# Will this change to a Trainium2 kernel pass its check?

The kernel runs 3 model parts in a row (vith, stable3, phimoe) on the 8 cores of one Trainium2 chip. It is written with Tile and Bass and kept as a source tree under src/, which a build step joins into one file. The check builds it, runs it in the instruction-level simulator with the race detector on, and compares the outputs with a reference. The source before the change passes.

## The change

~~~diff
--- a/src/common/norm.py
+++ b/src/common/norm.py
@@ -1,4 +1,4 @@
-from src.common.types import EPS, OP
+from src.common.types import FN, OP
 def part(k, n, x, rows, width, quarters):
     w = width // 4
     for i in quarters:
@@ -23,4 +23,14 @@
     mv = k.t.mv[rows, n % 3]
     k.dve.wait_ge(k.s.n_rs, n + 1)
     k.dve.tensor_scalar(out, x, mv[:, 0:1], mv[:, 2:3], OP.subtract, OP.mult).then_inc(k.s.n_xn, 1)
+def shift(k, n):
+    s, mv = k.s, k.t.mv[:, n % 3]
+    k.pool.tensor_scalar(mv[:, 5:6], mv[:, 0:1], -1.0, None, OP.mult).then_inc(s.n_sh, 1)
+    k.pool.wait_ge(s.n_rs, n + 1)
+    k.pool.wait_ge(s.n_sh, 1)
+    k.pool.tensor_tensor(mv[:, 4:5], mv[:, 5:6], mv[:, 2:3], OP.mult).then_inc(s.n_sh, 1)
+def center_act(k, n, x, rows, out):
+    mv = k.t.mv[rows, n % 3]
+    k.act.wait_ge(k.s.n_sh, 2)
+    k.act.activation(out, x, FN.Identity, scale=mv[:, 2:3], bias=mv[:, 4:5]).then_inc(k.s.n_xn, 1)
 
--- a/src/common/sems.py
+++ b/src/common/sems.py
@@ -4,7 +4,7 @@
     "mark_v", "mark_f", "mark_s",
     "cst", "cst_d",
     "colf", "wsc", "wsv", "wup",
-    "n_st", "n_ag", "n_sd", "n_rs", "n_xn",
+    "n_st", "n_ag", "n_sd", "n_rs", "n_sh", "n_xn",
     "rv",
     "cb_a", "cb_d",
     "rp",
--- a/src/phimoe/finish.py
+++ b/src/phimoe/finish.py
@@ -1,8 +1,7 @@
 from src.common.exchange import GAIN, push, to_first
 from src.common.types import OP
 from src.phimoe.config import ROWS
-def send_input(k, after_a):
-    k.pool.wait_ge(k.s.a_free, after_a)
+def send_input(k):
     for h in range(2):
         dst, src = k.t.res[:, :, h * 128 : h * 128 + 128], k.t.y1[ROWS, h * 1024 : h * 1024 + 1024]
         push(k, dst, src, k.s.r_res, k.s.t_y, rearrange="R (i p) (S n) -> S (R p) i n", sizes={"i": 2, "S": 8})
--- a/src/phimoe/load.py
+++ b/src/phimoe/load.py
@@ -1,6 +1,6 @@
 import concourse.bass as bass
 from src.common.exchange import GAIN, PAIR_GAIN, SENT
-from src.common.stream import load
+from src.common.stream import N, load
 from src.phimoe import experts
 from src.phimoe.config import PIECES
 from src.phimoe.plan import FIRST, MIDDLE, MIDDLE_B
@@ -47,6 +47,8 @@
     for i, arrived in enumerate((k.s.r_h, k.s.r_h1)):
         k.sp.wait_ge(arrived, PAIR_GAIN)
         load(k, f"hall{i}", t.hall[:, i], k.hall[:, i, :], window=8)
+    for n in (N["hall0"], N["hall1"]):
+        k.sp.wait_ge(k.s.ld[n % 16], 16 * (n // 16 + 1))
     for h in range(2):
         cols = slice(h * 1024, h * 1024 + 1024)
         load(k, f"dn02{h}", t.w_dn_a1[:, 0, cols], w[0, 256:384, cols], window=8)
--- a/src/phimoe/norm.py
+++ b/src/phimoe/norm.py
@@ -1,15 +1,16 @@
 from src.common import norm
 from src.common.exchange import SENT, push
 from src.phimoe.config import ROWS
-def part(k, n, after_a, quarters):
-    k.dve.wait_ge(k.s.a_free, after_a)
+def part(k, n, quarters):
     return norm.part(k, n, k.t.y1[ROWS, :2048], ROWS, 2048, quarters)
 def root(k, n, after_a):
-    norm.root(k, n, ROWS, part(k, n, after_a, range(2, 4)))
+    k.dve.wait_ge(k.s.a_free, after_a)
+    norm.root(k, n, ROWS, part(k, n, range(2, 4)))
+    norm.shift(k, n)
 def send(k, n):
     for sem in (k.s.t_p1, k.s.t_p2):
-        k.dve.wait_ge(sem, 2 * SENT)
-    norm.center(k, n, k.t.y1[ROWS, :2048], ROWS, k.t.h[ROWS, :])
+        k.act.wait_ge(sem, 2 * SENT)
+    norm.center_act(k, n, k.t.y1[ROWS, :2048], ROWS, k.t.h[ROWS, :])
     k.pool.wait_ge(k.s.n_xn, n + 1)
     for i, recv in enumerate((k.s.r_h, k.s.r_h1)):
         push(k, k.hall[:, i, :], k.t.h[32 + 16 * i : 48 + 16 * i, :], recv, k.s.t_h, repeat="R p n -> S (R p) n")
--- a/src/stable3/finish.py
+++ b/src/stable3/finish.py
@@ -1,21 +1,23 @@
 from src.common.exchange import GAIN, credit, to_first
 from src.common.fold import chunk, sums
 from src.stable3.out_proj import arrived
-def fold_rows(k, h, a):
-    s, T, pe, act, rows, slot = k.s, k.t, k.pe, k.act, slice(32, 64), k.pa[a % 2]
+def fold_rows(k, h, n):
+    s, T, pe, rows = k.s, k.t, k.pe, slice(32, 64)
+    eng, copy, free, full, ring = ((k.dve, k.dve.tensor_copy, s.d_free, s.d_full, k.pd), (k.act, k.act.copy, s.a_free, s.a_full, k.pa))[h]
+    slot = ring[n % 2]
     for i in range(2):
         pe.wait_ge(arrived(k, i)[h], GAIN)
-    pe.wait_ge(s.a_free, max(a - 1, 0))
+    pe.wait_ge(free, max(n - 1, 0))
     sums(k, slot, T.inbox3, 1280 * h, 320, last=False)
     for c in range(4):
         op = pe.matmul(slot[chunk(c), 0, :320], T.eye[:96, rows], T.y0[:, 320 * c : 320 * c + 320], start=False, stop=True)
-    op.then_inc(s.a_full, 1)
-    act.wait_ge(s.a_full, a + 1)
+    op.then_inc(full, 1)
+    eng.wait_ge(full, n + 1)
     for c in range(4):
         lo = 1280 * h + 320 * c
-        op = act.copy(T.y1[rows, lo : lo + 320], slot[chunk(c), 0, :320])
-    op.then_inc(s.a_free, 1)
-    return a + 1
+        op = copy(T.y1[rows, lo : lo + 320], slot[chunk(c), 0, :320])
+    op.then_inc(free, 1)
+    return n + 1
 def fold_tile(k, i, a):
     s, T, pe, act, slot = k.s, k.t, k.pe, k.act, k.pa[a % 2]
     pe.wait_ge(s.a_free, max(a - 1, 0))
@@ -29,11 +31,11 @@
     act.wait_ge(s.a_full, a + 1)
     act.copy(T.y1b[:, i], slot[:, :, :320]).then_inc(s.a_free, 1)
     return a + 1
-def give_credit(k, after_a):
+def give_credit(k, after_a, after_d):
     k.pool.wait_ge(k.s.a_free, after_a)
+    k.pool.wait_ge(k.s.d_free, after_d)
     credit(k, k.s.cr2)
-def send_rows(k, y1, after_a):
-    k.pool.wait_ge(k.s.a_free, after_a)
+def send_rows(k, y1):
     dst = y1[:, :].rearrange("(i r p) n -> r i p n", i=2, r=8)
     for rank, send in to_first(k):
         send(dst[rank], k.t.y1[32:64, :], k.s.r_y10, k.s.t_y)
--- a/src/stable3/order.py
+++ b/src/stable3/order.py
@@ -63,8 +63,8 @@
     a, d = also("last", a, d)
     for c in range(4):
         a, d = chunk(k, u, c, a, d, flipped, c % 2)
-    if t == 0:
-        qkv.order_tokens(k, 1)
+        if t == 0 and c == 1:
+            qkv.order_tokens(k, 1)
     return a, d
 def first(k, a, d, y0):
     def second_rows(a, d):
@@ -76,30 +76,32 @@
     def third_rows(a, d):
         return a, vith_order.fold(k, 2, d)
     phimoe_load.middle_b(k)
-    a, d = pair(k, 0, a, d, v=second_rows, scores=second_columns, last=third_rows)
+    a, d = pair(k, 0, a, d, v=second_rows, weights=second_columns, last=third_rows)
     phimoe_load.late_b(k, d)
     phimoe_load.late_a0(k)
     vith_finish.send_rows(k, y0, (2, 0), d)
     return a, d
 def second(k, a, d, y1):
     rows = []
-    def fold(a, d):
-        a = finish.fold_rows(k, len(rows), a)
+    def fold_low(a, d):
+        d = finish.fold_rows(k, 0, d)
+        k.dve.wait_ge(k.s.d_free, d)
+        phimoe_norm.part(k, 9, range(2))
+        return a, d
+    def fold_high(a, d):
+        a = finish.fold_rows(k, 1, a)
         rows.append(a)
-        if len(rows) == 1:
-            phimoe_norm.part(k, 9, a, range(2))
-        else:
-            finish.give_credit(k, a)
-            phimoe_finish.send_input(k, a)
-            finish.send_rows(k, y1, a)
+        finish.give_credit(k, a, d)
+        phimoe_finish.send_input(k)
+        finish.send_rows(k, y1)
         return a, d
     def norm(a, d):
-        phimoe_norm.root(k, 9, rows[1])
+        phimoe_norm.root(k, 9, rows[0])
         return a, d
     def send(a, d):
         phimoe_norm.send(k, 9)
         return a, d
     def backs(a, d):
         return a, route.backs(k, d)
-    return pair(k, 2, a, d, v=fold, qk=fold, weights=norm, maxima=send, last=backs)
+    return pair(k, 2, a, d, v=fold_low, qk=fold_high, weights=norm, maxima=send, last=backs)
 
~~~

## Review

The change moves fold_rows halves to two engines, shifts norm work to Pool and Activation, and adds n_sh. Nothing has been read yet. What order of calls does src/stable3/order.py set around pair, first and second?

~~~text
$ cat -n src/stable3/order.py | sed -n '1,80p'
1	from src.common import warm
2	from src.common.exchange import SENT
3	from src.common.types import FN
4	from src.phimoe import finish as phimoe_finish
5	from src.phimoe import load as phimoe_load
6	from src.phimoe import norm as phimoe_norm
7	from src.phimoe import route
8	from src.stable3 import attend, finish, out_proj, qkv
9	from src.vith import finish as vith_finish
10	from src.vith import order as vith_order
11	def chunk(k, i, c, a, d, held, ring):
12	    n = out_proj.project(k, i, c, (a, d)[ring], held, ring)
13	    a, d = (a, n) if ring else (n, d)
14	    if c % 2:
15	        out_proj.send(k, i, c // 2, a, d)
16	    return a, d
17	def scores(k, i, a, d, cols):
18	    for b in range(2):
19	        d = attend.row_max(k, i, b, d, cols)
20	    return d
21	def weights(k, i, a, lifted):
22	    for b in range(2):
23	        a = attend.weights(k, i, b, a, lifted)
24	    return a
25	def pair(k, t, a, d, **extra):
26	    u = t + 1
27	    def also(place, a, d):
28	        return extra[place](a, d) if place in extra else (a, d)
29	    a = rows = qkv.project(k, "qk", t, a)
30	    qkv.rotate(k, t, rows)
31	    d = qkv.project(k, "v", t, d, by=k.dve)
32	    a, d = also("v", a, d)
33	    qkv.project(k, "qk", u, a + 1, range(5))
34	    cols = qkv.columns(k, t, a)
35	    if t == 0:
36	        warm.table(k, FN.Exp)
37	    a = rows = qkv.project(k, "qk", u, a + 1, range(5, 10))
38	    a, d = also("qk", a, d)
39	    qkv.rotate(k, u, rows)
40	    d = scored = scores(k, t, a, d, cols)
41	    a, d = also("scores", a, d)
42	    a = qkv.project(k, "v", u, a)
43	    if t == 2:
44	        phimoe_load.late(k, a)
45	    a = cols = qkv.columns(k, u, a)
46	    d = lifted = attend.lift_tile(k, t, d, scored)
47	    a = weighed = weights(k, t, a, lifted)
48	    a, d = also("weights", a, d)
49	    d = attend.row_max(k, u, 0, d, cols)
50	    a, d = also("maxima", a, d)
51	    d = scored = attend.row_max(k, u, 1, d, cols)
52	    d = mixed = attend.values(k, t, d, weighed)
53	    d = lifted = attend.lift_tile(k, u, d, scored)
54	    a = flipped = out_proj.flip_mix(k, t, a, mixed)
55	    if t == 0:
56	        k.act.wait_ge(k.s.t_p0, 2 * SENT)
57	    a = weighed = weights(k, u, a, lifted)
58	    for c, ring in enumerate((1, 0, 1)):
59	        a, d = chunk(k, t, c, a, d, flipped, ring)
60	    d = mixed = attend.values(k, u, d, weighed)
61	    a, d = chunk(k, t, 3, a, d, flipped, 0)
62	    a = flipped = out_proj.flip_mix(k, u, a, mixed)
63	    a, d = also("last", a, d)
64	    for c in range(4):
65	        a, d = chunk(k, u, c, a, d, flipped, c % 2)
66	    if t == 0:
67	        qkv.order_tokens(k, 1)
68	    return a, d
69	def first(k, a, d, y0):
70	    def second_rows(a, d):
71	        d = vith_order.fold(k, 1, d)
72	        vith_finish.norm_group(k, 8, 1, d)
73	        return a, d
74	    def second_columns(a, d):
75	        return a, vith_finish.flip_group(k, 8, 1, d)
76	    def third_rows(a, d):
77	        return a, vith_order.fold(k, 2, d)
78	    phimoe_load.middle_b(k)
79	    a, d = pair(k, 0, a, d, v=second_rows, scores=second_columns, last=third_rows)
80	    phimoe_load.late_b(k, d)
~~~

Lines 25 to 68 showed the order in pair: project, v hook, qk hook, scores, weights, maxima, last, then order_tokens. Line 79 shows second_columns in the scores place before the change. What do qkv.project, rotate, columns and order_tokens wait for and increment, and on which engines?

~~~text
$ cat -n src/stable3/qkv.py | sed -n '1,80p'
1	from src.common.exchange import GAIN
2	from src.common.flip import blocks
3	from src.common.stream import N
4	from src.common.types import I32, ONE, OP
5	from src.stable3.config import HEADS, KT
6	def order_tokens(k, g):
7	    s, T = k.s, k.t
8	    k.pool.wait_ge((s.r_n1, s.r_n2)[g], GAIN)
9	    for t in range(2 * g, 2 * g + 2):
10	        src = T.alln[:, g, :, :, t % 2 * 16 : t % 2 * 16 + 16].rearrange("p r j q -> p j r q")
11	        k.pool.tensor_copy(T.hn[:, :, t * 128 : t * 128 + 128].rearrange("p j (r q) -> p j r q", r=8), src).then_inc(s.hn, 1)
12	def prepare(k, after_a):
13	    T, pool = k.t, k.pool
14	    pool.memset(T.mix3[:, :, 320:], 0.0)
15	    for n in ("cos", "sin"):
16	        pool.wait_ge(k.s.ld[N[n] % 16], 16 * (N[n] // 16 + 1))
17	    for h in range(2):
18	        half = slice(h * 10, h * 10 + 10)
19	        pool.tensor_copy(T.cs[:, :, half], T.angles[:, 0])
20	        pool.tensor_scalar(T.sn[:, :, half], T.angles[:, 1], 2.0 * h - 1.0, None, OP.mult)
21	    pool.wait_ge(k.s.a_full, after_a)
22	    pool.memset(T.v3[:, :, :, 80:81], 1.0)
23	    pool.memset(T.qk3[:, :, :HEADS, 80:82].bitcast(I32), 0)
24	    pool.memset(T.qk3[:, :, HEADS:, 80:82].bitcast(I32), ONE)
25	    pool.memset(T.qk3[:, :, :, 82:].bitcast(I32), 0).then_inc(k.s.cst_d, 1)
26	def project(k, part, t, n, js=range(KT), by=None):
27	    s, T, pe, act = k.s, k.t, k.pe, by or k.act
28	    free, full, ring = (s.d_free, s.d_full, k.pd) if by else (s.a_free, s.a_full, k.pa)
29	    slot, parts = ring[n % 2], {"qk": (0, 1), "v": (2,)}[part]
30	    if js[0] == 0:
31	        pe.wait_ge(s.hn, t + 1)
32	        pe.wait_ge(s.cb_d, 10)
33	        pe.wait_ge(free, max(n - 1, 0))
34	    for j in js:
35	        tokens = T.hn[:, j, t * 128 : t * 128 + 128]
36	        for u, x in enumerate(parts):
37	            pe.matmul(slot[:, u, :320], tokens, T.w3[:, j, x], start=j == 0, stop=False)
38	    if js[-1] < KT - 1:
39	        return n
40	    for u, x in enumerate(parts):
41	        op = pe.matmul(slot[:, u, :320], T.rows4[:], T.row3[:, :, x * 160 : x * 160 + 160], start=False, stop=True)
42	    op.then_inc(full, 1)
43	    act.wait_ge(s.cst_d, 3)
44	    act.wait_ge(full, n + 1)
45	    heads = slot[:, : len(parts), :320].rearrange("p s (h e) -> p s h e", e=80)
46	    if part == "v":
47	        (act.tensor_copy if by else act.copy)(T.v3[:, t, :, :80], heads[:, 0]).then_inc(free, 1)
48	    else:
49	        act.wait_ge(s.rp, 2 * max(t - 1, 0))
50	        rot, rest = (x.rearrange("p (s h) e -> p s h e", s=2) for x in (T.rot[:, t % 2], T.qk3[:, t]))
51	        act.copy(rot, heads[:, :, :, :20])
52	        act.copy(rest[:, :, :, 20:80], heads[:, :, :, 20:]).then_inc(s.a_free, 1)
53	    return n + 1
54	def rotate(k, t, after_a):
55	    s, T, dve = k.s, k.t, k.dve
56	    cs, sn = (x[:, t, :].unsqueeze(1).to_broadcast([128, 8, 20]) for x in (T.cs, T.sn))
57	    rot, turn = T.rot[:, t % 2], T.turn
58	    dve.wait_ge(s.cst_d, 3)
59	    dve.wait_ge(s.a_free, after_a)
60	    dve.wait_ge(s.rp, 2 * t)
61	    dve.tensor_tensor(turn[:, 0], rot, cs, OP.mult)
62	    dve.tensor_tensor(turn[:, 1, :, :10], rot[:, :, 10:], sn[:, :, :10], OP.mult)
63	    dve.tensor_tensor(turn[:, 1, :, 10:], rot[:, :, :10], sn[:, :, 10:], OP.mult).then_inc(s.rp, 1)
64	    dve.wait_ge(s.rp, 2 * t + 1)
65	    dve.tensor_tensor(T.qk3[:, t, :, :20], turn[:, 0], turn[:, 1], OP.add).then_inc(s.rp, 1)
66	def columns(k, t, a):
67	    s, T = k.s, k.t
68	    out = blocks(k.pa[a % 2], 8, 128)
69	    k.pe.wait_ge(s.rp, 2 * t + 2)
70	    k.pe.wait_ge(s.a_free, max(a - 1, 0))
71	    for i in range(8):
72	        op = k.pe.transpose(out[:, i, :], T.qk3[:, t, i, :], T.eye[:])
73	    op.then_inc(s.a_full, 1)
74	    k.act.wait_ge(s.a_full, a + 1)
75	    k.act.copy(T.qkT3[:, :, t * 128 : t * 128 + 128], out).then_inc(s.a_free, 1)
76	    return a + 1
~~~

qkv.py lines 6 to 11 showed order_tokens on Pool waiting for r_n1 or r_n2 and incrementing hn, and project lines 28 to 44 the ring waits. What do common/norm.py part, root and center wait for, and what counts do they raise?

~~~text
$ cat -n src/common/norm.py | sed -n '1,40p'
1	from src.common.types import EPS, OP
2	def part(k, n, x, rows, width, quarters):
3	    w = width // 4
4	    for i in quarters:
5	        op = k.dve.bn_stats(k.t.st[rows, n % 3, i, :], x[:, i * w : (i + 1) * w])
6	    return op
7	def whole(k, n, x, rows):
8	    for i, cols in enumerate((slice(0, 512), slice(512, 1024), slice(1024, 1280))):
9	        op = k.dve.bn_stats(k.t.st[rows, n % 3, i, :], x[:, cols])
10	    return op
11	def root(k, n, rows, last, pieces=4):
12	    s, dve = k.s, k.dve
13	    st, mv = k.t.st[rows, n % 3, :pieces], k.t.mv[rows, n % 3]
14	    last.then_inc(s.n_st, 1)
15	    dve.wait_ge(s.n_st, n + 1)
16	    dve.bn_aggr(mv[:, 0:2], st[:]).then_inc(s.n_ag, 1)
17	    k.pool.wait_ge(s.n_ag, n + 1)
18	    mv = k.t.mv[:, n % 3]
19	    k.pool.tensor_tensor(mv[:, 3:4], mv[:, 1:2], k.t.eps[:, 0:1], OP.add).then_inc(s.n_sd, 1)
20	    k.pool.wait_ge(s.n_sd, n + 1)
21	    k.pool.tensor_tensor(mv[:, 2:3], mv[:, 3:4], k.t.eps[:, 1:2], OP.pow).then_inc(s.n_rs, 1)
22	def center(k, n, x, rows, out):
23	    mv = k.t.mv[rows, n % 3]
24	    k.dve.wait_ge(k.s.n_rs, n + 1)
25	    k.dve.tensor_scalar(out, x, mv[:, 0:1], mv[:, 2:3], OP.subtract, OP.mult).then_inc(k.s.n_xn, 1)
~~~

common/norm.py lines 11 to 25 showed n_ag, n_sd, n_rs raised in order with thresholds n+1. Where in src/ do the names y1, mv, n_xn, n_rs and t_p1 or t_p2 appear, as writers, readers or waits?

~~~text
$ grep -rnE '\by1\b|\.mv\b|n_xn|n_rs|"mv"|t_p1|t_p2' src
src/stable3/order.py:84:def second(k, a, d, y1):
src/stable3/order.py:94:            finish.send_rows(k, y1, a)
src/stable3/plan.py:22:    "y1": (178816, (64, 2560), BF, 7, 9),
src/stable3/finish.py:16:        op = act.copy(T.y1[rows, lo : lo + 320], slot[chunk(c), 0, :320])
src/stable3/finish.py:35:def send_rows(k, y1, after_a):
src/stable3/finish.py:37:    dst = y1[:, :].rearrange("(i r p) n -> r i p n", i=2, r=8)
src/stable3/finish.py:39:        send(dst[rank], k.t.y1[32:64, :], k.s.r_y10, k.s.t_y)
src/stable3/finish.py:40:def send_tile(k, i, y1, after_a):
src/stable3/finish.py:42:    dst = y1[i][:, :].rearrange("(r p) (h c n) -> r c p h n", r=8, h=2, c=4)
src/schedule.py:10:    vith_sends = (s.t_mix, 2), (s.t_h20, 1), (s.t_h2, 3), (s.t_n, 2), (s.t_p0, 2), (s.t_p1, 2), (s.t_p2, 2)
src/schedule.py:24:    y1 = [nc.dram_tensor(f"y1_{g}", [n, 2560], BF) for g, n in enumerate((256, 128, 128))]
src/schedule.py:41:    done = {(s.r_y10, TO_FIRST): [y1[0][:, :]]}
src/schedule.py:43:        a, d = stable3.second(k, a, d, y1[0])
src/schedule.py:45:    store_group(k, outs[1], 0, y1[0], 2)
src/schedule.py:47:    done |= {(s.r_y11, TO_FIRST): [y1[1][:, :]], (s.r_y12, TO_FIRST): [y1[2][:, :]]}
src/schedule.py:48:    done |= {(s.t_m, 2 * SENT): [y1[1][:, :]]}
src/schedule.py:50:        a, d = phimoe.first_pass(k, a, d, y1[1:])
src/schedule.py:55:        store_rows(k, outs[1][256 + 128 * i : 384 + 128 * i, :], y1[1 + i], 2)
src/common/norm.py:13:    st, mv = k.t.st[rows, n % 3, :pieces], k.t.mv[rows, n % 3]
src/common/norm.py:18:    mv = k.t.mv[:, n % 3]
src/common/norm.py:21:    k.pool.tensor_tensor(mv[:, 2:3], mv[:, 3:4], k.t.eps[:, 1:2], OP.pow).then_inc(s.n_rs, 1)
src/common/norm.py:23:    mv = k.t.mv[rows, n % 3]
src/common/norm.py:24:    k.dve.wait_ge(k.s.n_rs, n + 1)
src/common/norm.py:25:    k.dve.tensor_scalar(out, x, mv[:, 0:1], mv[:, 2:3], OP.subtract, OP.mult).then_inc(k.s.n_xn, 1)
src/common/warm.py:12:    k.act.activation(k.t.mv[:, 0, 7:8], k.t.eps[:, 0:1], fn)
src/common/sections.py:13:        "eye low lowT sel eps st mv rcp y0 row3 rows4 w3 hn w_o3 cs sn P3a0 P3a1 P3b0 P3b1 part3 y1 qkT3 qk3 v3 mix3 inbox3 "
src/common/consts.py:15:    "mv": (2208, (128, 3, 8), F32, 0, 8),
src/common/sems.py:7:    "n_st", "n_ag", "n_sd", "n_rs", "n_xn",
src/common/sems.py:19:    "t_p0", "t_p1", "t_p2", "t_q0", "t_q1", "t_m",
src/vith/norm2.py:18:    pool.wait_ge(s.n_xn, n + 1)
src/vith/norm2.py:22:    pe.wait_ge(s.n_xn, n + 1)
src/vith/norm2.py:36:    k.pool.wait_ge(s.n_xn, n + 1)
src/vith/mlp.py:10:    return ((k.t.part0[:], k.s.t_p0), (k.t.part1[:], k.s.t_p1), (k.t.part2[:], k.s.t_p2))[m % 3]
src/vith/finish.py:36:    k.pe.wait_ge(s.n_xn, n + 1)
src/vith/out_proj.py:10:    pool.wait_ge(s.n_xn, 6)
src/vith/embed.py:20:    pe.wait_ge(s.n_xn, t + 1)
src/phimoe/norm.py:6:    return norm.part(k, n, k.t.y1[ROWS, :2048], ROWS, 2048, quarters)
src/phimoe/norm.py:10:    for sem in (k.s.t_p1, k.s.t_p2):
src/phimoe/norm.py:12:    norm.center(k, n, k.t.y1[ROWS, :2048], ROWS, k.t.h[ROWS, :])
src/phimoe/norm.py:13:    k.pool.wait_ge(k.s.n_xn, n + 1)
(42 lines in all)
~~~

The grep showed the writers of y1. Hazards named: bytes of h, the DVE wait on t_p1 and t_p2 that moves to Activation, the d ring counts, Pool blocking on r_n2. What does attend.py do with the d ring?

~~~text
$ cat -n src/stable3/attend.py | sed -n '1,80p'
1	from src.common.flip import blocks
2	from src.common.softmax import exp_scores, lift, multiply, neg_max, weigh
3	from src.common.types import AX
4	from src.stable3.config import HEADS
5	def tile(x, h, i):
6	    return x[:, h, i * 128 : i * 128 + 128]
7	def weights_of(k, i, b):
8	    T = k.t
9	    return ((T.P3a0, T.P3a1), (T.P3b0, T.P3b1))[i % 2][b]
10	def row_max(k, i, b, d, after_a):
11	    T, ps, n = k.t, k.pd[d % 2], (i + 1) * 128
12	    k.pe.wait_ge(k.s.a_free, after_a)
13	    pieces = []
14	    for x in range(2):
15	        h = 2 * b + x
16	        pieces.append((ps[:, x, :n], tile(T.qkT3, h, i), T.qkT3[:, HEADS + h, :n], True, False))
17	        pieces.append((ps[:, x, n - 128 : n], T.eye[:], T.low[:], False, True))
18	    return neg_max(k, d, pieces, ps[:, :, :n], T.qk3[:, i, 2 * b : 2 * b + 2, 80], AX.X)
19	def lift_tile(k, i, d, scored):
20	    T, flat = k.t, blocks(k.pd[d % 2], 4, 128)
21	    return lift(k, d, max(scored, d - 1), flat, [T.qk3[:, i, h, :] for h in range(HEADS)], flat, T.qkT3[:, :HEADS, i * 128 : i * 128 + 128])
22	def weights(k, i, b, a, after_d):
23	    T, ps, n = k.t, k.pa[a % 2], (i + 1) * 128
24	    k.pe.wait_ge(k.s.d_free, after_d)
25	    pieces = []
26	    for x in range(2):
27	        h = 2 * b + x
28	        for j in range(i + 1):
29	            pieces.append((ps[:, x, j * 128 : j * 128 + 128], tile(T.qkT3, HEADS + h, j), tile(T.qkT3, h, i), True, j < i))
30	        pieces.append((ps[:, x, n - 128 : n], T.eye[:], T.lowT[:], False, True))
31	    return exp_scores(k, a, pieces, [(weights_of(k, i, b)[:, :, :n], ps[:, :, :n])])
32	def values(k, i, d, after_a):
33	    s, T, pe = k.s, k.t, k.pe
34	    sums = k.pd[d % 2][:, 0, :324].rearrange("p (h e) -> p h e", e=81)
35	    pe.wait_ge(s.a_free, after_a)
36	    pe.wait_ge(s.d_free, max(d - 1, 0))
37	    pieces = [(sums[:, h, :], tile(weights_of(k, i, h // 2), h % 2, j), T.v3[:, j, h, :], j == 0, j == i) for h in range(HEADS) for j in range(i + 1)]
38	    multiply(k, pieces).then_inc(s.d_full, 1)
39	    return weigh(k, d, 4 + i, sums, 4, T.mix3[:, i, :320].rearrange("p (h e) -> p h e", e=80))
~~~

attend.py lines 19 to 31 showed the count max(scored, d - 1) that lift_tile hands to lift, and the d_free wait of weights on PE; the memory map is open. Where does src/stable3/plan.py place y1 and the other tiles, and in which sections do they live?

~~~text
$ cat -n src/stable3/plan.py | sed -n '1,60p'
1	from src.common.types import BF, F32
2	TENSORS = {
3	    "row3": (9856, (128, 2, 480), BF, 2, 7),
4	    "bcol": (11776, (128, 20, 32), BF, 0, 2),
5	    "cs": (15616, (128, 4, 20), BF, 0, 7),
6	    "sn": (15776, (128, 4, 20), BF, 0, 7),
7	    "angles": (15936, (128, 2, 4, 10), BF, 0, 7),
8	    "raw3": (101376, (128, 3, 2, 10, 320), BF, 0, 3),
9	    "w3": (31744, (128, 10, 3, 320), BF, 2, 7),
10	    "tmp3": (195456, (128, 2, 960), F32, 2, 3),
11	    "alln": (190336, (128, 2, 8, 10, 32), BF, 4, 6),
12	    "hn": (200576, (128, 10, 512), BF, 4, 7),
13	    "w_o3": (16384, (128, 3, 2560), BF, 5, 7),
14	    "P3a0": (162816, (128, 2, 384), BF, 5, 7),
15	    "P3a1": (55040, (128, 2, 384), BF, 5, 7),
16	    "P3b0": (56576, (128, 2, 512), BF, 5, 7),
17	    "P3b1": (186496, (128, 2, 512), BF, 6, 7),
18	    "qkT3": (133120, (128, 8, 512), BF, 5, 7),
19	    "qk3": (141312, (128, 4, 8, 128), BF, 5, 7),
20	    "v3": (149504, (128, 4, 4, 81), BF, 5, 7),
21	    "part3": (152576, (128, 2, 2560), BF, 6, 7),
22	    "y1": (178816, (64, 2560), BF, 7, 9),
23	    "y1b": (20480, (128, 2, 2, 320), BF, 8, 9),
24	    "mix3": (4768, (128, 4, 384), BF, 4, 7),
25	    "inbox3": (165376, (128, 2, 2560), BF, 5, 9),
26	    "mT3": (175616, (128, 2, 3, 128), BF, 5, 7),
27	    "rot": (210816, (128, 2, 8, 20), F32, 5, 7),
28	    "turn": (2848, (128, 2, 8, 20), F32, 5, 7),
29	}
30	SMALL = ["g_s", "b_s", "cos", "sin"]
31	EARLY = ["q0", "q1", "k0", "k1", "v0", "v1"]
32	LATE = ["w_o30", "w_o31", "w_o32"]
~~~

The phimoe tiles matter for h. Where does src/phimoe/plan.py place it, and in which sections does it live?

~~~text
$ cat -n src/phimoe/plan.py | sed -n '1,80p'
1	from concourse import mybir
2	from src.common.types import BF, F32
3	from src.phimoe.config import PIECES
4	TENSORS = {
5	    "gates": (8352, (128, 2, 2), BF, 0, 8),
6	    "gates_all": (8896, (128, 2, 16), BF, 0, 8),
7	    "chosen_all": (8960, (128, 2, 16), BF, 4, 8),
8	    "gates_f": (11808, (128, 4), F32, 4, 8),
9	    "chosen": (11840, (128, 4), F32, 4, 8),
10	    "chosen_b": (11872, (128, 4), BF, 4, 8),
11	    "count": (11904, (128, 1), mybir.dt.int32, 4, 8),
12	    "route": (11936, (128, 72), F32, 4, 8),
13	    "pick": (12224, (128, 2, 128), BF, 4, 8),
14	    "pick_g": (12736, (128, 2, 128), BF, 4, 8),
15	    "place_b": (13248, (128, 2, 16), BF, 4, 8),
16	    "slot": (13312, (128, 2), F32, 4, 9),
17	    "places": (14144, (16, 2, 128), BF, 4, 9),
18	    "w_gate0": (75776, (128, 16, 448), BF, 3, 8),
19	    "w_gate1": (90112, (128, 12, 448), BF, 3, 8),
20	    "w_gate1b": (100864, (128, 4, 448), BF, 4, 8),
21	    "w_upm": (104448, (128, 2, 16, 448), BF, 4, 8),
22	    "w_dn_b": (62720, (128, 3, 2048), BF, 7, 8),
23	    "w_dn_a0": (190336, (128, 2, 2048), BF, 7, 8),
24	    "w_dn_a1": (39936, (128, 2, 2048), BF, 8, 8),
25	    "h": (58624, (64, 2048), BF, 7, 7),
26	    "hall": (31744, (128, 2, 2048), BF, 8, 8),
27	    "hid_rows": (4768, (128, 512), BF, 8, 8),
28	    "sg": (48128, (128, 448), F32, 8, 8),
29	    "hid4": (29696, (128, 4, 128), BF, 8, 8),
30	    "hxT": (25600, (128, 16, 128), BF, 8, 8),
31	    "yx": (16384, (128, 2048), BF, 8, 9),
32	    "backs": (50944, (128, 8, 256), BF, 7, 9),
33	    "inbox4": (200576, (128, 2, 8, 128), BF, 8, 9),
34	    "res": (177152, (128, 2, 256), BF, 7, 9),
35	    "y2": (199552, (128, 2, 2, 128), BF, 8, 9),
36	    "part4": (133120, (128, 2, 2048), BF, 8, 9),
37	    "yx2": (141312, (128, 2048), BF, 8, 9),
38	    "extra": (145408, (128, 2048), BF, 8, 9),
39	    "back2": (149504, (128, 256), BF, 8, 9),
40	}
41	EARLY = ["g_p", "b_p", "gates", "gates_all"]
42	FIRST = [f"gate0{i}" for i in range(PIECES)] + [f"gate1{i}" for i in range(PIECES - 2)]
43	MIDDLE = [f"gate1{i}" for i in range(PIECES - 2, PIECES)] + [f"up{x}{i}" for i in range(PIECES // 2 - 1) for x in range(2)]
44	MIDDLE_B = [f"up{x}{i}" for i in range(PIECES // 2 - 1, PIECES) for x in range(2)]
45	LATE_A0 = ["dn00", "dn01"]
46	LATE_B = [f"dn1{j}" for j in range(3)]
47	LATE_A1 = ["hall0", "hall1", "dn020", "dn021", "dn03", "dn13"]
~~~

The plans gave h at 58624 and y1 at 178816. Which tiles of src/vith occupy those bytes in the sections before?

~~~text
$ grep -rnE '^ +"[a-zA-Z0-9_]+": \([0-9]+, \(' src/vith
src/vith/plan.py:3:    "b_qkv": (2848, (1, 3, 160), BF, 0, 0),
src/vith/plan.py:4:    "row_qkv": (3808, (128, 3, 160), BF, 0, 0),
src/vith/plan.py:5:    "bcol_a": (4768, (128, 10, 32), BF, 0, 0),
src/vith/plan.py:6:    "hT": (16384, (128, 10, 768), BF, 0, 0),
src/vith/plan.py:7:    "xn": (31744, (128, 2, 1280), BF, 0, 0),
src/vith/plan.py:8:    "w_raw": (44544, (128, 3, 10, 160), BF, 0, 0),
src/vith/plan.py:9:    "w_qkv": (54144, (128, 3, 10, 160), BF, 0, 0),
src/vith/plan.py:10:    "xs": (190336, (128, 6, 1280), BF, 0, 0),
src/vith/plan.py:11:    "qk": (36864, (128, 6, 4, 128), BF, 0, 1),
src/vith/plan.py:12:    "v": (63744, (128, 6, 2, 81), BF, 0, 1),
src/vith/plan.py:13:    "qkT": (65696, (128, 4, 768), BF, 0, 1),
src/vith/plan.py:14:    "P": (16384, (128, 2, 6, 768), BF, 1, 1),
src/vith/plan.py:15:    "w_o": (75776, (128, 10, 1280), BF, 0, 2),
src/vith/plan.py:16:    "w_up": (139776, (128, 10, 640), BF, 0, 4),
src/vith/plan.py:17:    "w_down": (152576, (128, 5, 1280), BF, 0, 4),
src/vith/plan.py:18:    "own": (165376, (96, 1280), BF, 0, 2),
src/vith/plan.py:19:    "b_o": (205696, (96, 1280), BF, 0, 2),
src/vith/plan.py:20:    "b_down": (208256, (96, 1280), BF, 0, 3),
src/vith/plan.py:21:    "xo": (190336, (96, 1280), F32, 1, 2),
src/vith/plan.py:22:    "got": (167936, (96, 8, 160), BF, 1, 2),
src/vith/plan.py:23:    "mix": (170496, (128, 6, 160), BF, 1, 2),
src/vith/plan.py:24:    "mT": (172416, (128, 10, 96), BF, 2, 2),
src/vith/plan.py:25:    "h2": (174336, (96, 1280), BF, 2, 2),
src/vith/plan.py:26:    "h2T": (176896, (128, 3, 10, 2, 16), BF, 2, 4),
src/vith/plan.py:27:    "x1": (178816, (96, 1280), F32, 2, 6),
src/vith/plan.py:28:    "all2": (16384, (128, 3, 8, 10, 2, 16), BF, 2, 4),
src/vith/plan.py:29:    "h2r": (183936, (128, 2, 1280), BF, 2, 3),
src/vith/plan.py:30:    "hid0": (50944, (128, 5, 256), BF, 3, 4),
src/vith/plan.py:31:    "hid1": (53504, (128, 5, 256), BF, 3, 4),
src/vith/plan.py:32:    "part0": (56064, (128, 1280), BF, 3, 4),
src/vith/plan.py:33:    "part1": (58624, (128, 1280), BF, 3, 6),
src/vith/plan.py:34:    "part2": (61184, (128, 1280), BF, 3, 6),
src/vith/plan.py:35:    "inbox": (64256, (128, 2, 2, 1280), BF, 3, 6),
src/vith/plan.py:36:    "y0": (183936, (96, 1280), BF, 4, 8),
src/vith/plan.py:37:    "n1": (186496, (96, 1280), BF, 4, 5),
src/vith/plan.py:38:    "nT": (189056, (128, 2, 10, 32), BF, 3, 6),
~~~

vith/plan.py lines 33 to 38 put part1 and part2 over h and n1 over P3b1. flip_group moves relative to other work. What do norm_group, flip_group and send_rows in src/vith/finish.py read, write and wait for?

~~~text
$ cat -n src/vith/finish.py | sed -n '1,75p'
1	from src.common import norm
2	from src.common.exchange import GAIN, credit, push, to_first
3	from src.common.flip import blocks, flip
4	from src.common.fold import fold
5	from src.vith.config import GROUPS
6	def fold_group(k, g, d):
7	    s, T = k.s, k.t
8	    u = GROUPS[g]
9	    rows = slice(32 * u, 32 * u + 32)
10	    k.pe.wait_ge(s.cst_d, 2)
11	    k.dve.wait_ge(s.xo, 2)
12	    add, out = (lambda c, x=x: x[rows, 320 * c : 320 * c + 320] for x in (T.x1, T.y0))
13	    sel = T.sel if g else T.sel2
14	    return fold(k, d, T.inbox[:, 1 - g % 2], 0, 320, (s.r_in0, s.r_in1)[g % 2], 2 * GAIN * (g // 2 + 1), add, out, sel)
15	def give_credit(k, g, after_d):
16	    k.pool.wait_ge(k.s.d_free, after_d)
17	    if g == 0:
18	        credit(k, k.s.cr0)
19	def send_rows(k, y0, us, after_d):
20	    k.pool.wait_ge(k.s.d_free, after_d)
21	    for rank, send in to_first(k):
22	        for u in us:
23	            dst = y0[u][:, :].rearrange("(i r p) n -> r i p n", r=8, p=16)
24	            send(dst[rank], k.t.y0[32 * u : 32 * u + 32, :], (k.s.r_y00, k.s.r_y01, k.s.r_y02)[u], k.s.t_y)
25	def norm_group(k, n, g, after_d):
26	    u = GROUPS[g]
27	    rows = slice(32 * u, 32 * u + 32)
28	    k.dve.wait_ge(k.s.d_free, after_d)
29	    x, out = k.t.y0[rows, :], k.t.n1[rows, :]
30	    norm.root(k, n, rows, norm.whole(k, n, x, rows), 3)
31	    norm.center(k, n, x, rows, out)
32	def flip_group(k, n, g, d):
33	    s, T, u = k.s, k.t, GROUPS[g]
34	    rows = slice(32 * u, 32 * u + 32)
35	    out = blocks(k.pd[d % 2], 10, 32)
36	    k.pe.wait_ge(s.n_xn, n + 1)
37	    k.pe.wait_ge(s.d_free, max(d - 1, 0))
38	    flip(k, out, T.n1[:], rows, range(10), 10).then_inc(s.d_full, 1)
39	    k.dve.wait_ge(s.d_full, d + 1)
40	    k.dve.tensor_copy(T.nT[:, g], out).then_inc(s.d_free, 1)
41	    k.pool.wait_ge(s.d_free, d + 1)
42	    push(k, T.alln[:, g], T.nT[:, g], (s.r_n1, s.r_n2)[g], s.t_n, repeat="R p j n -> S p R j n")
43	    return d + 1
~~~

flip_group waits n_xn on PE and pushes on Pool. Pool's earlier wait on r_n2 stands ahead of sends, and the pushes that raise r_n2 decide whether Pool can block there. On which engine do push, credit and to_first in src/common/exchange.py run, and what do they wait for?

~~~text
$ cat -n src/common/exchange.py | sed -n '1,80p'
1	from concourse.replica_groups import get_cc_xor_peer_info
2	from src.common.types import ALL
3	GAIN = 16
4	PAIR_GAIN = 32
5	SENT = 16
6	TO_FIRST = 96
7	def hello(k):
8	    k.pool.remote_sem_update_broadcast(k.s.hello, k.s.t_cr, bir_kernel_barrier=ALL)
9	def push(k, dst, src, recv, sent, **pattern):
10	    k.pool.remote_dma_broadcast_einops(dst, src, recv, sent, **pattern)
11	def scatter_tile(k, inbox, part, recv, sent):
12	    push(k, inbox, part, recv, sent, rearrange="R (S p) n -> S (R p) n")
13	def credit(k, sem):
14	    k.pool.remote_sem_update_broadcast(sem, k.s.t_cr)
15	def to_first(k):
16	    for arm in k.pool.switch_core_id():
17	        rank = arm.logical % 8
18	        peer = get_cc_xor_peer_info(arm.logical, rank, node_id_4=arm.node_id_4)
19	        def send(dst, src, recv, sent, own=True, quarter=None):
20	            mask = peer.peer_dma_mask
21	            engines = mask.bit_count() if rank or own else 0
22	            if quarter is not None:
23	                bits = [e for e in range(16) if mask >> e & 1][quarter * engines // 4 : (quarter + 1) * engines // 4]
24	                mask = sum(1 << e for e in bits)
25	            if engines:
26	                k.pool.remote_dma(dst, src, recv, sent, peer.peer_pid, peer.peer_routing_id, mask)
27	            if quarter in (None, 3):
28	                if engines < SENT:
29	                    k.pool.sem_inc(sent, SENT - engines)
30	                if rank or not own:
31	                    k.pool.sem_inc(recv, TO_FIRST if rank else SENT)
32	        yield rank, send
~~~

The row maxima at lines 49 and 51 and the lift at line 53 follow the moved flip_group on the Vector ring. What do neg_max, lift, exp_scores and weigh in src/common/softmax.py wait for and raise?

~~~text
$ cat -n src/common/softmax.py | sed -n '1,70p'
1	from src.common.types import FN, OP, SCALE
2	def multiply(k, pieces):
3	    for out, lhsT, rhs, start, stop in pieces:
4	        op = k.pe.matmul(out, lhsT, rhs, start=start, stop=stop)
5	    return op
6	def neg_max(k, d, pieces, scores, out, axis):
7	    s = k.s
8	    k.pe.wait_ge(s.d_free, max(d - 1, 0))
9	    multiply(k, pieces).then_inc(s.d_full, 1)
10	    k.dve.wait_ge(s.d_full, d + 1)
11	    k.dve.tensor_reduce(out, scores, axis, OP.max, negate=True).then_inc(s.d_free, 1)
12	    return d + 1
13	def lift(k, d, after, blocks, sources, moved, out):
14	    s = k.s
15	    k.pe.wait_ge(s.d_free, after)
16	    for i, src in enumerate(sources):
17	        op = k.pe.transpose(blocks[:, i, :], src, k.t.eye[:])
18	    op.then_inc(s.d_full, 1)
19	    k.dve.wait_ge(s.d_full, d + 1)
20	    k.dve.tensor_copy(out, moved).then_inc(s.d_free, 1)
21	    return d + 1
22	def exp_scores(k, a, pieces, moves):
23	    s = k.s
24	    k.pe.wait_ge(s.a_free, max(a - 1, 0))
25	    multiply(k, pieces).then_inc(s.a_full, 1)
26	    k.act.wait_ge(s.a_full, a + 1)
27	    for out, scores in moves:
28	        op = k.act.activation(out, scores, FN.Exp, scale=SCALE)
29	    op.then_inc(s.a_free, 1)
30	    return a + 1
31	def weigh(k, d, n, sums, count, out):
32	    s, dve = k.s, k.dve
33	    r = k.t.rcp[:, n % 2, :count]
34	    dve.wait_ge(s.d_full, d + 1)
35	    dve.reciprocal(r, sums[:, :, 80]).then_inc(s.rv, 1)
36	    dve.wait_ge(s.rv, n + 1)
37	    dve.tensor_tensor(out, sums[:, :, :80], r.unsqueeze(2).to_broadcast([128, count, 80]), OP.mult).then_inc(s.d_free, 1)
38	    return d + 1
~~~

softmax.py lines 6 to 38 showed the waits by counts. The reads of part1 and part2 before h is written are the last open point. Who writes them and raises t_p1 and t_p2 in src/vith/mlp.py?

~~~text
$ cat -n src/vith/mlp.py | sed -n '1,70p'
1	from src.common.consts import col
2	from src.common.exchange import GAIN, SENT, scatter_tile
3	from src.common.stream import N
4	from src.common.types import FN
5	from src.vith.config import HID, KT
6	from src.vith.norm2 import BY_ACT, first_group
7	def hidden(k, g):
8	    return (k.t.hid0, k.t.hid1)[g % 2]
9	def part(k, m):
10	    return ((k.t.part0[:], k.s.t_p0), (k.t.part1[:], k.s.t_p1), (k.t.part2[:], k.s.t_p2))[m % 3]
11	def up(k, g, u, f, a, i=None, held=None):
12	    s, T, pe = k.s, k.t, k.pe
13	    cols = slice(0, 256) if g else slice(i * 128, i * 128 + 128)
14	    ps = k.pa[a % 2][:, 0, cols]
15	    if f == 0:
16	        if g:
17	            pe.wait_ge((s.r_h21, s.r_h22)[g - 1], GAIN)
18	        pe.wait_ge(s.wup, 1)
19	    pe.wait_ge(s.a_free, max(a - 1, 0))
20	    for j in range(KT):
21	        if g == f == 0 and j in (0, BY_ACT):
22	            pe.wait_ge((s.a_free, s.d_free)[j > 0], held[j > 0])
23	        tokens = T.all2[:, u, :, j].rearrange("p r i q -> p i r q") if g else first_group(k)[:, j, cols]
24	        op = pe.matmul(ps, T.w_up[:, j, f::HID], tokens, start=j == 0, stop=j == KT - 1)
25	    op.then_inc(s.a_full, 1)
26	    k.act.wait_ge(s.a_full, a + 1)
27	    k.act.activation(hidden(k, g)[:, f, cols], ps, FN.Gelu_apprx_tanh, bias=col(k, "b_up", f)).then_inc(s.a_free, 1)
28	    return a + 1
29	def down(k, g, i, a, d, after_a, between=None):
30	    s, T, pe = k.s, k.t, k.pe
31	    m = 2 * g + i
32	    room, sent = part(k, m)
33	    pe.wait_ge(s.ld[N["w_down"] % 16], 16 * (N["w_down"] // 16 + 1))
34	    for c in range(2):
35	        if c and between:
36	            d = between(d)
37	        eng, free, full, n, ring = ((k.act, s.a_free, s.a_full, a, k.pa), (k.dve, s.d_free, s.d_full, d, k.pd))[c]
38	        ps = ring[n % 2]
39	        pe.wait_ge(free, max(n - 1, 0))
40	        for h in range(2):
41	            lo = c * 640 + h * 320
42	            for f in range(HID):
43	                if c == h == 0:
44	                    pe.wait_ge(s.a_free, after_a - HID + 1 + f)
45	                op = pe.matmul(ps[:, h, :320], hidden(k, g)[:, f, i * 128 : i * 128 + 128], T.w_down[:, f, lo : lo + 320], start=f == 0, stop=f == HID - 1)
46	        op.then_inc(full, 1)
47	        eng.wait_ge(full, n + 1)
48	        if m >= 3:
49	            eng.wait_ge(sent, SENT * (m // 3))
50	        out = room[:, c * 640 : c * 640 + 640].rearrange("p (h n) -> p h n", h=2)
51	        (eng.copy if eng is k.act else eng.tensor_copy)(out, ps[:, :, :320]).then_inc(free, 1)
52	    return a + 1, d + 1
53	def send(k, g, i, after_a, after_d):
54	    s = k.s
55	    room, sent = part(k, 2 * g + i)
56	    if g == 2 and i == 0:
57	        k.pool.wait_ge(s.cr0, GAIN)
58	    k.pool.wait_ge(s.a_free, after_a)
59	    k.pool.wait_ge(s.d_free, after_d)
60	    scatter_tile(k, k.t.inbox[:, 1 - g % 2, i], room, (s.r_in0, s.r_in1)[g % 2], sent)
~~~

mlp.py lines 47 to 60 show part1 and part2 written by Activation and Vector, then read by a send that raises t_p1 or t_p2. Does the changed kernel pass the check?

## Verdict

1. The change folds the low columns of y1[32:64] on Vector's d ring, centres h on Activation, moves order_tokens and flip_group, and makes SP wait for hall loads.
2. y1: fold_low's copy raises d_free, which Vector awaits before bn_stats; root awaits a_free for the high half. n_st, n_ag and Pool's n_sh carry both to Activation. Pool's give_credit awaits both rings before send_input and send_rows.
3. The mv columns: n_sh 1 orders column 5, n_rs column 2, n_sh 2 column 4. Pool alone raises n_sh.
4. h shares bytes with part1 and part2, formerly guarded on Vector by t_p1 and t_p2; Activation, h's new writer, now awaits them.
5. n_xn: Activation's tenth increment follows Vector's ninth through n_ag and n_sh.
6. Weightiest risk: flip_group reads n1 later, and P3b1 overlaps n1 (186496). Its d_full and d_free precede lift_tile's; weights(u) awaits that d_free on PE, and Activation writes only after a_full. Closed.
7. Pool awaits r_n2 before its later sends, but each core's flip_group push is earlier on Pool, so no cycle appears. SP's hall waits follow both hall loads.
8. Ring counts stay relative: lift waits max(scored, d-1). DMA timing was not read; likely harmless.

Forecast: passes.

## The check

~~~text
tile_stack_vith_stable3_phimoe.py: 45 modules, 1939 lines
Relative error of output 0 in the simulator: 3.502e-03
Relative error of output 1 in the simulator: 5.018e-03
Relative error of output 2 in the simulator: 6.048e-03
1 passed
~~~

## What the pass rests on

The check answered that the changed kernel passes, with relative errors of 3.502e-03, 5.018e-03 and 6.048e-03. The split of fold_rows over two engines makes Pool depend on Vector for the low half of y1. Without Pool's wait on d_free in give_credit, does the check find the reads of y1 unordered?

In give_credit Pool waits for d_free, which Vector raises after it has copied the low 1280 columns into y1[32:64]. send_input and send_rows lost their own waits, so this line guards their reads of these columns. The wait on a_free covers Activation's high half: PE runs both folds in order, but between them, in the lines of pair that were read, PE awaits rp 6, raised by rotate ahead of fold_low on Vector, and no later d_free. Without the line no read wait orders Vector's copy before Pool's sends, so the kernel should fail with a data race on y1.

~~~diff
--- a/src/stable3/finish.py
+++ b/src/stable3/finish.py
@@ -33,7 +33,6 @@
     return a + 1
 def give_credit(k, after_a, after_d):
     k.pool.wait_ge(k.s.a_free, after_a)
-    k.pool.wait_ge(k.s.d_free, after_d)
     credit(k, k.s.cr2)
 def send_rows(k, y1):
     dst = y1[:, :].rearrange("(i r p) n -> r i p n", i=2, r=8)
~~~

The build succeeds and the run then stops with a RaceCondition of the race detector: Pool's remote send reads y1[32:64] in the low columns while nothing orders it after Vector's tensor_copy of fold_low.

~~~text
tile_stack_vith_stable3_phimoe.py: 45 modules, 1938 lines
E   concourse.bass_interp.WorkerRaceCondition: Worker process crashed during simulation: 1 (exit code 1), 2 (exit code 1), 3 (exit code 1), 4 (exit code 1), 5 (exit code 1), 6 (exit code 1), 7 (exit code 1), 8 (exit code 1)
E   Worker 1 raised bass_rust.RaceCondition: Single-core race (core 0)
E   READ(timed_kernel/y1_165) without proper synchronization with prior op WRITE(timed_kernel/y1_165) which is DVE instruction #208, but this READ is only synchronized with DVE instructions through #206.
E   Prior Instruction I-7420 : DVE TensorCopy wait:S[d_full]>=56 out=[dt.bfloat16@timed_kernel/y1_165_set+81920:[[2560, 32], [1, 320]]] in=[dt.float32@pd1_set:[[1024, 32], [1, 320]]]  layer=timed_kernel
E   Current Instruction I-7491 :  PL RemoteDMABroadcastHostgenTriggerAnt out=[dt.bfloat16@timed_kernel/res_201_set:[[512, 128], [256, 2], [1, 128]]] in=[dt.bfloat16@timed_kernel/y1_165_set+81920:[[2560, 32], [1, 1024]]] contiguous_bytes=256 remote_sem=144 remote_sem_name=r_res local_sem_update=SyncUpdate(sync_type='semaphore', id=158, ant_name='t_y', update_mode='sem-add-imm', update_value=16, update_reg=None) src_stride_d=256 src_stride_i=4194304 src_stride_j=262144 dst_stride_s=4194304 dst_stride_i=512 dst_stride_j=262144 dim_i=2 dim_j=16 dst_shared=False cce=0 cce_dtype=0 replica_group_size=8 port_peer_only=False  layer=timed_kernel
E   Prior WRITE AP: PhysicalAccessPattern(ap=[[2560, 32], [1, 320]], offset=81920, dtype=dt.bfloat16, dynamic_ap_info=None, memref='timed_kernel/y1_165', memsetref='timed_kernel/y1_165_set', shape_register=None, bass_ap=None)
E   Current READ AP: PhysicalAccessPattern(ap=[[2560, 16], [40960, 2], [1, 128]], offset=81920, dtype=dt.bfloat16, dynamic_ap_info=None, memref='timed_kernel/y1_165', memsetref='timed_kernel/y1_165_set', shape_register=None, bass_ap=None)
E   Shadow view of prior WRITE:1662
E   Shadow view of current READ:1726
E   Prior Instruction Traceback:
E     File "test_sim_stack_vith_stable3_phimoe.py", line 1161, in test_tile_stack_vith_stable3_phimoe
E       _rtest()
E     File "test_sim_stack_vith_stable3_phimoe.py", line 867, in test_tile_stack_vith_stable3_phimoe
E       _ret = tile_stack_vith_stable3_phimoe_kernel(tc, ins, outs)
E     File "src/main.py:13, in tile_stack_vith_stable3_phimoe_kernel
E       schedule__run(common_kernel__open_kernel(tc, ins, outs))
E     File "src/schedule.py:43, in schedule__run
E       a, d = stable3_order__second(k, a, d, y1[0])
E     File "src/stable3/order.py:106, in stable3_order__second
E       return stable3_order__pair(k, 2, a, d, v=fold_low, qk=fold_high, weights=norm, maxima=send, last=backs)
E     File "src/stable3/order.py:32, in stable3_order__pair
E       a, d = also("v", a, d)
E     File "src/stable3/order.py:28, in also
E       return extra[place](a, d) if place in extra else (a, d)
E     File "src/stable3/order.py:87, in fold_low
E       d = stable3_finish__fold_rows(k, 0, d)
E     File "src/stable3/finish.py:18, in stable3_finish__fold_rows
E       op = copy(T.y1[rows, lo : lo + 320], slot[common_fold__chunk(c), 0, :320])
E   Current Instruction Traceback:
E     File "test_sim_stack_vith_stable3_phimoe.py", line 1161, in test_tile_stack_vith_stable3_phimoe
E       _rtest()
E     File "test_sim_stack_vith_stable3_phimoe.py", line 867, in test_tile_stack_vith_stable3_phimoe
E       _ret = tile_stack_vith_stable3_phimoe_kernel(tc, ins, outs)
E     File "src/main.py:13, in tile_stack_vith_stable3_phimoe_kernel
E       schedule__run(common_kernel__open_kernel(tc, ins, outs))
E     File "src/schedule.py:43, in schedule__run
E       a, d = stable3_order__second(k, a, d, y1[0])
E     File "src/stable3/order.py:106, in stable3_order__second
E       return stable3_order__pair(k, 2, a, d, v=fold_low, qk=fold_high, weights=norm, maxima=send, last=backs)
E     File "src/stable3/order.py:38, in stable3_order__pair
...
E     File "concourse/bass.py", line 830, in remote_dma_broadcast_einops
E   caused by RuntimeError: in instruction I-7491: OpDebugInfo(OpDebugInfoData { op_name: None, tensorizer_id: None, filename: Some("tile_stack_vith_stable3_phimoe.py"), lineno: Some(270), bass_funcname: Some("common_exchange__push"), kernel_name: Some("test_tile_stack_vith_stable3_phimoe:timed_kernel"), 
E   (The other workers' errors are in this exception's `raised`, and on stderr.)
1 failed
~~~

## Why

In src/stable3/finish.py, fold_rows now copies the low columns of tile y1 on Vector, which raises d_free, and the high columns on Activation, which raises a_free. Pool waits for both counts in give_credit, ahead of send_input and send_rows, whose own waits the change removed. With the d_free wait taken out, the run stopped with a RaceCondition: Pool's send into res read y1 bytes written by Vector instruction #208, while synchronized with Vector only through #206. That run isolates this one wait; the n_sh chain, Activation's waits on t_p1 and t_p2, the moved flip_group and order_tokens, and SP's hall waits were not tested apart. In the versions that passed, Pool's sends out of tile y1 came after a Pool wait on the free count of each engine that had copied into it; without Vector's, the run raced.

Read before the verdict: src/stable3/order.py:1-80, src/stable3/qkv.py:1-80, src/common/norm.py:1-40, src/stable3/attend.py:1-80, src/stable3/plan.py:1-60, src/phimoe/plan.py:1-80, src/vith/finish.py:1-75, src/common/exchange.py:1-80, src/common/softmax.py:1-70, src/vith/mlp.py:1-70.
